# Will this change to a Trainium2 kernel pass its check?

The kernel runs 3 model parts in a row (w2v, aftf, olmo1) on the 8 cores of one Trainium2 chip. It is written with Tile and Bass and kept as a source tree under src/, which a build step joins into one file. The check builds it, runs it in the instruction-level simulator with the race detector on, and compares the outputs with a reference. The source before the change passes.

## The change

~~~diff
--- a/src/aftf/features.py
+++ b/src/aftf/features.py
@@ -3,7 +3,7 @@
 from src.aftf.config import TILES, TOKENS
 class Features:
     def __init__(self, env, space, weights, h, near_t):
-        self.env, self.weights, self.h, self.near_t = env, weights, h, near_t
+        self.env, self.weights, self.h, self.near_t, self.first = env, weights, h, near_t, None
         flat = [P, TOKENS]
         self.heavy, self.held = space.tile(flat, BF16, "heavy"), space.tile(flat, BF16, "heavy_v")
         self.gate, self.gated, self.inv = (space.tile(flat, F32, n) for n in ("gate", "gated", "den_inv"))
@@ -18,7 +18,8 @@
     def _project(self, j, bank):
         ps = self.env.arena.bank(bank, [P, TOKENS], F32, f"aftf_proj{j}")
         for k in range(KT):
-            self.last = self.env.nc.tensor.matmul(ps[:], self.weights.kvq.views[j][:, k, :], self.h[:, :, k, :], start=k == 0, stop=k == KT - 1)
+            last = self.env.nc.tensor.matmul(ps[:], self.weights.kvq.views[j][:, k, :], self.h[:, :, k, :], start=k == 0, stop=k == KT - 1)
+            self.first = self.first or last
         return ps
     def keys(self):
         nc, b, ps = self.env.nc, self.bias[:, 0:1], self._project(0, 3)
--- a/src/olmo1/glu.py
+++ b/src/olmo1/glu.py
@@ -45,10 +45,9 @@
         for block in self.blocks:
             block.done()
         return self.hid
-def down_product(env, blocks, hid, part, t, between={}):
+def down_product(env, blocks, hid, part, t):
     nc, last = env.nc, None
     for c in range(WIDTH // BANK):
-        between.get(c, lambda: None)()
         ps = env.arena.bank(4 * (1 - t % 2) + c, [P, BANK], F32, "down_ps")
         for i in range(HID_TILES):
             w = blocks[i // 2].view[:, i % 2, c * BANK : (c + 1) * BANK]
--- a/src/schedule.py
+++ b/src/schedule.py
@@ -101,7 +101,7 @@
     f.biases()
     rest.step(6)
     f.keys()
-    env.stream.more(3, f.last)
+    env.stream.more(3, f.first)
     f.values()
     f.turn_keys()
     f.denominator()
@@ -127,7 +127,7 @@
     m.biases()
     warm(env, 4, 2.5)
     fold.step(16)
-    env.stream.more(5, m.up(0))
+    env.stream.more(4, m.up(0))
     for i in range(1, aftf_config.HID_TILES):
         fold.step(4)
         m.up(i)
@@ -161,10 +161,9 @@
     space, hid, res, part = state
     parts = [part, space.tile([P, olmo1_config.WIDTH], BF16, "part1")]
     finish.send_share(env, lands, parts[0], 0)
-    sent = []
-    glu.down_product(env, weights.down, hid, parts[1], 1, {3: lambda: sent.append(finish.add_shares(env, lands, res, 0))})
+    glu.down_product(env, weights.down, hid, parts[1], 1)
     finish.send_share(env, lands, parts[1], 1)
-    finish.store(env, lands, sent[0], 0)
-    warm(env, 4, 2.2)
+    finish.store(env, lands, finish.add_shares(env, lands, res, 0), 0)
+    warm(env, 6, 1.5)
     finish.store(env, lands, finish.add_shares(env, lands, res, 1), 1)
 
--- a/src/w2v/attend.py
+++ b/src/w2v/attend.py
@@ -7,8 +7,8 @@
 from src.w2v.mixing import Mixing
 from src.w2v.qkv import Heads, Projection
 PROJECT = [
-    *(("C", 0), ("N", 0), ("T", 0), ("T", 1), ("C", 1), ("N", 1), ("W", 0.8), ("C", 2), ("T", 2), ("T", 3), ("B",), ("N", 2), ("C", 3), ("W", 0.8)),
-    *(("Q", 0, 0), ("K", 0, 0), ("V", 0, 0), ("T", 4), ("N", 3), ("C", 4), ("L",), ("N", 4), ("Q", 0, 1), ("K", 0, 1), ("T", 5), ("V", 0, 1)),
+    *(("C", 0), ("N", 0), ("T", 0), ("T", 1), ("C", 1), ("N", 1), ("W", 0.8), ("C", 2), ("L",), ("T", 2), ("T", 3), ("B",), ("N", 2), ("C", 3), ("W", 0.8)),
+    *(("Q", 0, 0), ("K", 0, 0), ("V", 0, 0), ("T", 4), ("N", 3), ("C", 4), ("N", 4), ("Q", 0, 1), ("K", 0, 1), ("T", 5), ("V", 0, 1)),
     *(("T", 6), ("M", 2), ("Q", 1, 0), ("M", 2), ("K", 1, 0), ("T", 7), ("M", 2), ("V", 1, 0), ("T", 8), ("M", 2), ("R", 0, 0), ("T", 9), ("M", 2)),
     *(("M", 2), ("Q", 1, 1), ("M", 2), ("M", 2), ("K", 1, 1), ("M", 2), ("M", 2), ("V", 1, 1)),
 ]
@@ -46,7 +46,7 @@
         "N": entry.norm,
         "W": lambda us: warm(env, 7, us),
         "B": proj.fold,
-        "L": lambda: env.stream.more(13, entry.stats.last),
+        "L": lambda: env.stream.more(15, entry.stats.last),
         "T": entry.turn,
         "Q": lambda s, c: proj.queries_or_keys(0, s, c),
         "K": lambda s, c: proj.queries_or_keys(1, s, c),
~~~

## Review

The diff changes counts and anchors of env.stream.more in src/schedule.py and src/w2v/attend.py. This search starts from that call: where is more defined, which other places call it, and where is the stream object built?

~~~text
$ grep -rnE 'stream\.more|def more|Stream\(|stats\.last|f\.last|\.between|between=|down_product' src
src/olmo1/glu.py:48:def down_product(env, blocks, hid, part, t, between={}):
src/schedule.py:38:        env.stream = Stream(env, env.arena.space("ring").turns(SLOTS, [P, SLOT], BF16, "slot"))
src/schedule.py:58:    def more_loads():
src/schedule.py:104:    env.stream.more(3, f.last)
src/schedule.py:130:    env.stream.more(5, m.up(0))
src/schedule.py:156:    last = glu.down_product(env, olmo1.down, hid, part, 0)
src/schedule.py:165:    glu.down_product(env, weights.down, hid, parts[1], 1, {3: lambda: sent.append(finish.add_shares(env, lands, res, 0))})
src/common/norm.py:20:        self.last = last
src/common/stream.py:48:    def more(self, count, gate):
src/aftf/features.py:21:            self.last = self.env.nc.tensor.matmul(ps[:], self.weights.kvq.views[j][:, k, :], self.h[:, :, k, :], start=k == 0, stop=k == KT - 1)
src/w2v/mixing.py:20:    def more_banks(self):
src/w2v/attend.py:49:        "L": lambda: env.stream.more(13, entry.stats.last),
src/w2v/entry.py:18:        return self.stats.last
~~~

The search showed more defined at src/common/stream.py line 48, three callers with 13, f.last with 3 and m.up(0) with 5, and the Stream built at src/schedule.py line 38. This read follows that definition: what do count and gate do?

~~~text
$ cat -n src/common/stream.py | sed -n '1,75p'
1	from src.common.arena import SLOTS
2	from src.common.base import BF16, P
3	from src.common.order import wait_for
4	SLOT = 4096
5	class Block:
6	    def __init__(self, stream, srcs):
7	        self.stream, self.srcs, self.views, self.slot, self.over = stream, srcs, None, None, False
8	        assert all(s.shape[0] == P for s in srcs) and sum(s.shape[1] * s.shape[2] for s in srcs) <= SLOT
9	    @property
10	    def view(self):
11	        (one,) = self.views
12	        return one
13	    def done(self):
14	        self.stream.release(self)
15	def fetch(env, sem, tile, transfers, queue=None, behind=None):
16	    with env.tc.tile_critical(name="fetch", done={(sem, 16 * len(transfers)): [tile]}):
17	        wait_for(env, env.tc.active_crit_inst, behind)
18	        for dst, src in transfers:
19	            (queue or env.nc.sync).dma_start(dst, src).then_inc(sem, 16)
20	class Stream:
21	    def __init__(self, env, slots):
22	        self.env, self.slots, self.blocks, self.loaded, self.freed = env, slots, [], 0, 0
23	        self.sems = [env.tc.alloc_semaphore(f"slot{i}") for i in range(SLOTS)]
24	        self.gate, self.paused = None, True
25	    def plan(self, loads):
26	        new = [Block(self, src if isinstance(src, list) else [src]) for src in loads]
27	        self.blocks += new
28	        return new
29	    def fill(self, upto):
30	        while self.loaded < min(upto, len(self.blocks)):
31	            block = self.blocks[self.loaded]
32	            slot, at, block.views = self.slots(), 0, []
33	            block.slot = slot
34	            for src in block.srcs:
35	                _, k, n = src.shape
36	                block.views.append(slot[:, at : at + k * n].rearrange("p (k n) -> p k n", k=k))
37	                at += k * n
38	            fetch(self.env, self.sems[self.loaded % SLOTS], slot, list(zip(block.views, block.srcs)), behind=self.gate)
39	            self.loaded += 1
40	    def release(self, block):
41	        block.over = True
42	        while self.freed < len(self.blocks) and self.blocks[self.freed].over:
43	            self.freed += 1
44	        if not self.paused:
45	            self.fill(self.freed + SLOTS)
46	    def pause(self):
47	        self.paused = True
48	    def more(self, count, gate):
49	        self.gate = gate
50	        assert self.loaded + count <= self.freed + SLOTS
51	        self.fill(self.loaded + count)
52	    def resume(self, gate):
53	        self.paused, self.gate = False, gate
54	        self.fill(self.freed + SLOTS)
55	def row_tiles(w):
56	    return w[:, :].rearrange("(k p) n -> p k n", p=P)
57	def row_runs(w):
58	    return w[:, :].rearrange("(p k) n -> p k n", p=P)
~~~

Stream.more stores the gate for later fills, asserts loaded plus count at most freed plus SLOTS (line 50), and fills slots; SLOTS is imported from src/common/arena.py. This read follows that import: how large is the ring, and where does it lie?

~~~text
$ cat -n src/common/arena.py | sed -n '1,75p'
1	from math import prod
2	from concourse import mybir
3	from src.common.base import KIB
4	SLOT_BYTES = 8 * KIB
5	SLOTS = 16
6	ZONES = dict(hold=11 * KIB, lands=24 * KIB + 512, work=44 * KIB, ring=SLOTS * SLOT_BYTES)
7	LIMIT = 207 * KIB + 768
8	ALIGN = 32
9	BANK_BYTES = 2 * KIB
10	class Arena:
11	    def __init__(self, stack, tc):
12	        assert sum(ZONES.values()) <= LIMIT, sum(ZONES.values())
13	        self.sbuf = stack.enter_context(tc.sbuf_pool(name="arena", bufs=1))
14	        self.psum = stack.enter_context(tc.psum_pool(name="banks", bufs=1))
15	        self.base, at = {}, 0
16	        for name, size in ZONES.items():
17	            self.base[name] = at
18	            at += size
19	    @staticmethod
20	    def base_of_slot(n):
21	        return n * SLOT_BYTES
22	    def space(self, zone, skip=0, size=None):
23	        end = self.base[zone] + (ZONES[zone] if size is None else skip + size)
24	        assert end <= self.base[zone] + ZONES[zone]
25	        return Space(self, zone, self.base[zone] + skip, end)
26	    def bank(self, number, shape, dtype, name):
27	        assert number * BANK_BYTES + prod(shape[1:]) * mybir.dt.size(dtype) <= 8 * BANK_BYTES
28	        return self.psum.tile(shape, dtype, name=name, offset=number * BANK_BYTES)
29	    def banks(self, numbers, shape, dtype, name):
30	        return Turns(lambda i: self.bank(numbers[i % len(numbers)], shape, dtype, name))
31	class Turns:
32	    def __init__(self, make):
33	        self.make, self.count = make, 0
34	    def __call__(self):
35	        self.count += 1
36	        return self.make(self.count - 1)
37	class Space:
38	    def __init__(self, arena, zone, at, end):
39	        self.arena, self.zone, self.at, self.end = arena, zone, at, end
40	    def _take(self, shape, dtype):
41	        at, size = self.at, prod(shape[1:]) * mybir.dt.size(dtype)
42	        self.at += -(-size // ALIGN) * ALIGN
43	        assert self.at <= self.end, f"{self.zone}: {self.at - self.end} bytes too many"
44	        return at
45	    def tile(self, shape, dtype, name):
46	        return self.arena.sbuf.tile(shape, dtype, name=name, offset=self._take(shape, dtype))
47	    def turns(self, n, shape, dtype, name):
48	        places = [self._take(shape, dtype) for _ in range(n)]
49	        return Turns(lambda i: self.arena.sbuf.tile(shape, dtype, name=name, offset=places[i % n]))
50	    def sub(self, size):
51	        at = self.at
52	        self.at += -(-size // ALIGN) * ALIGN
53	        assert self.at <= self.end
54	        return Space(self.arena, self.zone, at, self.at)
55	    def over(self):
56	        return Space(self.arena, self.zone, self.at, self.end)
~~~

Two of the three callers of more and the down_product call at line 165 lie in src/schedule.py, as the first search showed. This read of that file asks: which stages run before the calls?

~~~text
$ cat -n src/schedule.py | sed -n '22,101p'
22	from src.olmo1 import config as olmo1_config
23	from src.olmo1 import entry, finish, glu
24	from src.olmo1 import loads as olmo1_loads
25	from src.olmo1.fold import Fold
26	from src.w2v import config as w2v_config
27	from src.w2v import loads as w2v_loads
28	from src.w2v import output, own
29	from src.w2v.attend import attend
30	from src.w2v.config import FULL, NEXT, OWN, REST
31	def run(tc, ins, outs):
32	    with ExitStack() as st:
33	        env = Env(tc, tc.nc, ins, outs)
34	        env.arena = Arena(st, tc)
35	        env.hold = env.arena.space("hold")
36	        st.enter_context(tc.manual_schedule(engines={ENG.PE, ENG.SP, ENG.Activation, ENG.DVE}))
37	        env.consts, env.cols = Consts(env), Columns()
38	        env.stream = Stream(env, env.arena.space("ring").turns(SLOTS, [P, SLOT], BF16, "slot"))
39	        plan = env.stream.plan
40	        weights = (
41	            w2v_loads.Weights(plan(w2v_loads.loads(ins))),
42	            aftf_loads.Weights(plan(aftf_loads.loads(ins))),
43	            olmo1_loads.Weights(plan(olmo1_loads.loads(ins))),
44	        )
45	        lands = FirstLands(env)
46	        with session(env, lands, 3):
47	            state = first_part(env, weights, lands)
48	        lands = SecondLands(env)
49	        with session(env, lands, 5):
50	            state = second_part(env, weights, lands, state)
51	        lands = LastLands(env)
52	        with session(env, lands, 4):
53	            last_part(env, weights[2], lands, state)
54	def first_part(env, weights, lands):
55	    arena, (w2v, aftf, _) = env.arena, weights
56	    side = arena.space("lands", skip=12 * 1024)
57	    held = {}
58	    def more_loads():
59	        env.cols.load(env, env.hold, 6, "w2v", w2v_config.VECTORS, env.nc.gpsimd)
60	        env.cols.load(env, env.hold, 7, "rest", aftf_config.VECTORS + olmo1_config.VECTORS, env.nc.gpsimd)
61	        held["near"] = Near(env, side)
62	        held["rows"] = own.load_rows(env, side)
63	    attend(env, more_loads, w2v, lands.mix)
64	    env.cols.turn(env, "w2v")
65	    env.cols.turn(env, "rest")
66	    near = held["near"]
67	    near.exponentials()
68	    tail = arena.space("work")
69	    z = tail.tile([P, KT, OWN], F32, "w2v_z")
70	    h2 = tail.tile([P, KT, OWN], BF16, "w2v_h2")
71	    y = env.hold.tile([P, KT, OWN], BF16, "y0")
72	    next_hids, rest_hids = tail.sub(1024), tail.sub(1024)
73	    scratch = tail.over()
74	    zb = scratch.tile([P, KT, OWN], BF16, "w2v_zb")
75	    res = own.residual(env, scratch, *held["rows"])
76	    warm(env, 4, 3.0)
77	    own.out_project(env, w2v.w_o, lands.mix, res, z, zb)
78	    full_hids = scratch.sub(1536)
79	    own.norm(env, scratch, z, zb, h2)
80	    acc = Accumulators(env, (5, 6, 7), OWN, "w2v_acc")
81	    def mlp(js, cols, banks, space, release):
82	        b_up = (env.cols.tiles["w2v"], env.cols["w2v_b_up"])
83	        return Pass(env, w2v.mlp, h2, b_up, acc, banks, space, js, cols, release)
84	    mlp(range(0, FULL), slice(0, OWN), (0, 1, 2), full_hids, True).run()
85	    own.add_bias(env, z)
86	    mlp(range(FULL, 8), NEXT, (0, 1, 2), next_hids, False).run()
87	    env.stream.pause()
88	    rest = mlp(range(FULL, 8), REST, (0, 1), rest_hids, True)
89	    output.add_up(env, acc, z, y, NEXT)
90	    x, a = y[:, :, NEXT], tail.over()
91	    load = tables.switch(env, tables.LOGEXP)
92	    norm = aftf_own.first_norm(env, a, x)
93	    h = a.tile([P, KT, 64], BF16, "aftf_h")
94	    mix = a.tile([P, aftf_config.TOKENS], BF16, "aftf_mix")
95	    norm.mean()
96	    norm.variance(load, then=tables.GELU)
97	    aftf_own.gather_norm(env, norm, h, lands.h1)
98	    rest.step(4)
99	    near.turn()
100	    f = Features(env, a.over(), aftf, lands.h1, near.turned)
101	    f.biases()
~~~

The ring holds 16 slots of 8 KiB (lines 4-6), and base_of_slot at line 20 suggests other tiles placed over ring slots; src/schedule.py showed attend at line 63 and pause at 87. This search follows base_of_slot: which lines use it, or open a ring space, or pass a skip?

~~~text
$ grep -rnE 'base_of_slot|"ring"|skip=|SLOT_BYTES|stream\.(pause|resume|plan|release|fill)|\.done\(\)|\.last\b' src
src/olmo1/glu.py:46:            block.done()
src/schedule.py:38:        env.stream = Stream(env, env.arena.space("ring").turns(SLOTS, [P, SLOT], BF16, "slot"))
src/schedule.py:39:        plan = env.stream.plan
src/schedule.py:56:    side = arena.space("lands", skip=12 * 1024)
src/schedule.py:87:    env.stream.pause()
src/schedule.py:104:    env.stream.more(3, f.last)
src/schedule.py:150:    env.stream.resume(first)
src/common/norm.py:20:        self.last = last
src/common/arena.py:4:SLOT_BYTES = 8 * KIB
src/common/arena.py:6:ZONES = dict(hold=11 * KIB, lands=24 * KIB + 512, work=44 * KIB, ring=SLOTS * SLOT_BYTES)
src/common/arena.py:20:    def base_of_slot(n):
src/common/arena.py:21:        return n * SLOT_BYTES
src/common/arena.py:22:    def space(self, zone, skip=0, size=None):
src/common/stream.py:14:        self.stream.release(self)
src/common/mlp.py:41:            block.done()
src/aftf/mlp.py:23:            self.weights.up.done()
src/aftf/mlp.py:32:            self.weights.down.done()
src/aftf/own.py:28:            block.done()
src/aftf/features.py:21:            self.last = self.env.nc.tensor.matmul(ps[:], self.weights.kvq.views[j][:, k, :], self.h[:, :, k, :], start=k == 0, stop=k == KT - 1)
src/aftf/features.py:38:        self.weights.kvq.done()
src/w2v/own.py:34:    env.stream.resume(last)
src/w2v/own.py:36:        block.done()
src/w2v/attend.py:27:    work, ring = env.arena.space("work"), env.arena.space("ring", skip=env.arena.base_of_slot(8))
src/w2v/attend.py:31:    env.stream.fill(1)
src/w2v/attend.py:49:        "L": lambda: env.stream.more(13, entry.stats.last),
src/w2v/attend.py:62:    weights.qkv.done()
src/w2v/entry.py:18:        return self.stats.last
~~~

The two hunks in src/w2v/attend.py move the L step and raise its count to 15. This read of that file asks: what do the steps before and after L do, and where is the memory of entry and projection placed?

~~~text
$ cat -n src/w2v/attend.py | sed -n '1,80p'
1	from src.common import tables
2	from src.common.base import BF16, CORES, P
3	from src.common.warm import warm
4	from src.w2v.config import OWN
5	from src.w2v.entry import Entry
6	from src.w2v.maxima import Maxima
7	from src.w2v.mixing import Mixing
8	from src.w2v.qkv import Heads, Projection
9	PROJECT = [
10	    *(("C", 0), ("N", 0), ("T", 0), ("T", 1), ("C", 1), ("N", 1), ("W", 0.8), ("C", 2), ("T", 2), ("T", 3), ("B",), ("N", 2), ("C", 3), ("W", 0.8)),
11	    *(("Q", 0, 0), ("K", 0, 0), ("V", 0, 0), ("T", 4), ("N", 3), ("C", 4), ("L",), ("N", 4), ("Q", 0, 1), ("K", 0, 1), ("T", 5), ("V", 0, 1)),
12	    *(("T", 6), ("M", 2), ("Q", 1, 0), ("M", 2), ("K", 1, 0), ("T", 7), ("M", 2), ("V", 1, 0), ("T", 8), ("M", 2), ("R", 0, 0), ("T", 9), ("M", 2)),
13	    *(("M", 2), ("Q", 1, 1), ("M", 2), ("M", 2), ("K", 1, 1), ("M", 2), ("M", 2), ("V", 1, 1)),
14	]
15	MIX_FIRST = [
16	    *(("E", 0, 0, 0), ("R", 0, 1), ("E", 0, 0, 1), ("M", 2), ("E", 0, 0, 2), ("M", 2), ("E", 0, 0, 3), ("M", 2), ("E", 0, 0, 4), ("M", 2)),
17	    *(("E", 0, 1, 0), ("M", 2), ("S", 0, 0), ("E", 0, 1, 1), ("M", 2), ("F", 0, 0), ("S", 0, 1), ("R", 1, 0)),
18	    *(("E", 0, 1, 2), ("M", 2), ("F", 0, 1), ("E", 0, 1, 3), ("M", 2), ("E", 0, 1, 4), ("M", 2), ("M", 2), ("S", 0, 2)),
19	]
20	MIX_SECOND = [
21	    *(("E", 1, 0, 0), ("F", 0, 2), ("S", 0, 3), ("E", 1, 0, 1), ("R", 1, 1), ("F", 0, 3), ("S", 0, 4), ("E", 1, 0, 2), ("F", 0, 4)),
22	    *(("E", 1, 0, 3), ("E", 1, 0, 4), ("E", 1, 1, 0), ("S", 1, 0), ("E", 1, 1, 1), ("F", 1, 0), ("S", 1, 1), ("E", 1, 1, 2), ("F", 1, 1)),
23	    *(("E", 1, 1, 3), ("E", 1, 1, 4), ("S", 1, 2), ("S", 1, 3), ("F", 1, 2), ("S", 1, 4), ("F", 1, 3), ("F", 1, 4)),
24	]
25	def attend(env, more_loads, weights, own):
26	    tables.switch(env, tables.LOGEXP)
27	    work, ring = env.arena.space("work"), env.arena.space("ring", skip=env.arena.base_of_slot(8))
28	    entry = Entry(env, ring)
29	    warm(env, 7, 4.5)
30	    entry.load(0, 2)
31	    env.stream.fill(1)
32	    entry.load(2, 5)
33	    heads = Heads(env, work)
34	    proj = Projection(env, ring, weights.qkv, entry.h, heads)
35	    proj.load()
36	    more_loads()
37	    mix = work.tile([P, CORES, OWN], BF16, "mix")
38	    maxima = Maxima(env, work, heads)
39	    mixing = Mixing(env, work, heads, proj.bias[:, 2:3], mix)
40	    def step(*names):
41	        for name in names:
42	            kind, *at = name
43	            steps[kind](*at)
44	    steps = {
45	        "C": entry.statistics,
46	        "N": entry.norm,
47	        "W": lambda us: warm(env, 7, us),
48	        "B": proj.fold,
49	        "L": lambda: env.stream.more(13, entry.stats.last),
50	        "T": entry.turn,
51	        "Q": lambda s, c: proj.queries_or_keys(0, s, c),
52	        "K": lambda s, c: proj.queries_or_keys(1, s, c),
53	        "V": proj.values,
54	        "M": maxima.step,
55	        "R": maxima.rows,
56	        "E": mixing.exponentials,
57	        "S": mixing.sums,
58	        "F": mixing.turn,
59	    }
60	    for name in PROJECT:
61	        step(name)
62	    weights.qkv.done()
63	    for name in MIX_FIRST:
64	        step(name)
65	    mixing.more_banks()
66	    for name in MIX_SECOND:
67	        step(name)
68	    env.links.scatter([(own[:], mix[:])], "R p S a -> S p R a")
~~~

The first search showed src/w2v/entry.py line 18 returning self.stats.last, which is the gate of the L step. This read of that file asks: which tiles does entry hold, where do they lie, and on which step does stats.last get its value?

~~~text
$ cat -n src/w2v/entry.py | sed -n '1,70p'
1	from src.common.base import ALU, BF16, D, KT, P
2	from src.common.norm import RowStats
3	from src.common.stream import fetch
4	from src.w2v.config import EPS, TILES, TOKENS
5	class Entry:
6	    def __init__(self, env, space):
7	        self.env = env
8	        self.x = [space.tile([P, 2, D], BF16, f"x_rows{i}") for i in range(TILES // 2)]
9	        self.h = space.tile([P, KT, TOKENS], BF16, "h_all")
10	        self.stats, self.columns = RowStats(env, space, 2, 3), {}
11	        self.turned = env.arena.banks((0, 1), [P, KT, P], BF16, "turned")
12	    def load(self, first, last):
13	        x = self.env.ins["w2v_x"][:, :].rearrange("(i t p) d -> i p t d", p=P, t=2)
14	        for i, tile in list(enumerate(self.x))[first:last]:
15	            fetch(self.env, self.env.tc.alloc_semaphore(f"x_rows{i}"), tile, [(tile[:], x[i])])
16	    def statistics(self, pair):
17	        self.columns[2 * pair], self.columns[2 * pair + 1] = self.stats(self.x[pair], EPS)
18	        return self.stats.last
19	    def norm(self, pair):
20	        for t in (2 * pair, 2 * pair + 1):
21	            x, (mean, rstd) = self.x[pair][:, t % 2, :], self.columns.pop(t)
22	            self.env.nc.vector.tensor_scalar(x, x, mean, rstd, ALU.subtract, ALU.mult)
23	    def turn(self, t):
24	        nc, x, ps = self.env.nc, self.x[t // 2][:, t % 2, :], self.turned()
25	        for k in range(KT):
26	            nc.tensor.transpose(ps[:, k, :], x[:, k::KT], self.env.consts.identity[:])
27	        dst = self.h[:, :, t * P : (t + 1) * P]
28	        nc.scalar.copy(dst, ps[:])
~~~

src/w2v/attend.py lines 27-34 place Entry and Projection from ring slot 8, under slots that L fills. Hazards: slots 14-15 over live tiles, SP blocked behind them, unloaded olmo1 views, lost orders in finish. Which sizes and tiles decide slots 13-15?

~~~text
$ grep -rnE '^(D|KT|P|TILES|TOKENS|OWN|CORES|HEADS|KIB|WIDTH|BANK|HID_TILES|FULL|EPS)\b.*=|^[A-Z_, ]+ = .*[0-9]|space\.(tile|turns|sub)|self\.bias\b|proj\.bias' src
src/olmo1/config.py:2:TOKENS = 256
src/olmo1/config.py:4:WIDTH = 2048
src/olmo1/config.py:6:HID = 1024
src/olmo1/config.py:7:HID_TILES = HID // P
src/olmo1/config.py:8:OWN = 64
src/olmo1/config.py:10:EPS = 1e-6
src/olmo1/config.py:11:OUT = 256
src/olmo1/config.py:12:PAIR = 2 * P
src/olmo1/config.py:13:VECTORS = ["olmo1_g_m"]
src/olmo1/fold.py:7:        self.second = space.turns(4, [P, PAIR], BF16, "fold_second")
src/olmo1/finish.py:7:    res = space.tile([P, ROW_TILES, OUT], BF16, "olmo_res")
src/olmo1/glu.py:7:        self.hid = space.tile([P, HID_TILES, TOKENS], BF16, "olmo_hid")
src/olmo1/glu.py:8:        self.silus = [space.tile([P, TOKENS], F32, f"silu{i}") for i in range(2)]
src/olmo1/entry.py:6:    unit = space.tile([P, KT, OWN], BF16, "olmo_unit")
src/schedule.py:155:    part = space.tile([P, olmo1_config.WIDTH], BF16, "part0")
src/schedule.py:162:    parts = [part, space.tile([P, olmo1_config.WIDTH], BF16, "part1")]
src/common/norm.py:11:        self.stats = space.turns(turns, [P, pair, 2, stats], F32, "row_stats")
src/common/norm.py:12:        self.mv = space.turns(turns, [P, pair, aggr], F32, "row_mv")
src/common/norm.py:13:        self.rstd = space.turns(turns, [P, pair], F32, "row_rstd")
src/common/norm.py:25:        self.env, self.z, self.zb, self.eps, self.n, self.gain, self.bias = env, z, zb, eps, z.shape[2], gain, bias
src/common/norm.py:29:        self.c = space.tile(wide, F32, f"{name}_centred")
src/common/norm.py:30:        self.cg = self.c if gain is None else space.tile(wide, F32, f"{name}_gained")
src/common/norm.py:31:        self.sq = space.tile(wide, BF16, f"{name}_square")
src/common/norm.py:32:        self.rstd = space.tile([P, self.n], F32, f"{name}_rstd")
src/common/norm.py:61:        for k in range(KT if self.bias is not None else 0):
src/common/norm.py:63:                nc.scalar.activation(out[:, k, :], out[:, k, :], ACT.Identity, bias=self.bias[:, k : k + 1])
src/common/norm.py:65:                nc.vector.tensor_scalar(out[:, k, :], out[:, k, :], self.bias[:, k : k + 1], None, ALU.add)
src/common/base.py:3:P = 128
src/common/base.py:4:CORES = 8
src/common/base.py:5:D = 1024
src/common/base.py:6:KT = D // P
src/common/base.py:15:BANK = 512
src/common/base.py:16:KIB = 1024
src/common/arena.py:4:SLOT_BYTES = 8 * KIB
src/common/arena.py:5:SLOTS = 16
src/common/arena.py:6:ZONES = dict(hold=11 * KIB, lands=24 * KIB + 512, work=44 * KIB, ring=SLOTS * SLOT_BYTES)
src/common/arena.py:7:LIMIT = 207 * KIB + 768
src/common/arena.py:8:ALIGN = 32
src/common/arena.py:9:BANK_BYTES = 2 * KIB
src/common/stream.py:4:SLOT = 4096
(123 lines in all)
~~~

The Projection built at src/w2v/attend.py line 34 takes its space from ring after Entry, and line 39 hands proj.bias to mixing. This read of src/w2v/qkv.py, imported at line 8 there, asks: which tiles does it put there?

~~~text
$ cat -n src/w2v/qkv.py | sed -n '1,75p'
1	from src.common.base import ACT, ALU, BANK, BF16, F32, KT, P
2	from src.common.stream import fetch
3	from src.w2v.config import CHUNKS, E, HEADS, SEG_TILES, TILES, TOKENS
4	class Heads:
5	    def __init__(self, env, space):
6	        nc = env.nc
7	        self.q = space.tile([P, HEADS, TOKENS], BF16, "q_heads")
8	        self.k = space.tile([P, HEADS, TOKENS], BF16, "k_heads")
9	        self.v = space.tile([P, TILES, HEADS, E + 1], BF16, "v_heads")
10	        for h in range(HEADS):
11	            other = self.other(h)
12	            nc.vector.memset(self.q[other, h, :], 0.0)
13	            nc.vector.memset(self.k[other, h, :], 0.0)
14	            nc.gpsimd.memset(self.k[other.start : other.start + 1, h, :], 1.0)
15	        nc.vector.memset(self.v[:, :, :, E : E + 1], 1.0)
16	    @staticmethod
17	    def own(h):
18	        return slice(E * h, E * h + E)
19	    @staticmethod
20	    def other(h):
21	        return slice(E * (1 - h), E * (1 - h) + E)
22	class Projection:
23	    def __init__(self, env, space, block, h, heads):
24	        self.env, self.h, self.heads, self.block = env, h, heads, block
25	        self.w = [space.tile([P, KT, P], BF16, f"qkv_gained{j}") for j in range(3)]
26	        self.bias = env.hold.tile([P, 3], F32, "qkv_bias")
27	        self.ps = env.arena.banks((2, 3), [P, BANK], F32, "qk_ps")
28	        self.vps = env.arena.banks((4,), [P, BANK // P, P], F32, "v_ps")
29	    def load(self):
30	        env = self.env
31	        self.gain, self.shift = (env.hold.tile([P, KT], BF16, f"norm_{n}") for n in "gb")
32	        self.rows = env.hold.tile([3, P], BF16, "qkv_bias_rows")
33	        order = "(p k) -> p k"
34	        for tile, name in ((self.gain, "w2v_g_a"), (self.shift, "w2v_b_a")):
35	            fetch(env, env.tc.alloc_semaphore(name), tile, [(tile[:], env.ins[name][:].rearrange(order, p=P))], env.nc.scalar)
36	        biases = [(self.rows[j : j + 1, :], env.ins[f"w2v_b_{n}"][:].unsqueeze(0)) for j, n in enumerate("qkv")]
37	        fetch(env, env.tc.alloc_semaphore("w2v_b_qkv"), self.rows, biases, env.nc.scalar)
38	    def fold(self):
39	        env, nc, g, shift = self.env, self.env.nc, self.gain[:], self.shift
40	        own = env.hold.tile([P, 3], F32, "qkv_own_bias")
41	        turned = env.arena.bank(5, [P, 4], BF16, "bias_turn")
42	        nc.tensor.transpose(turned[:, 0:3], self.rows[:], env.consts.identity[0:3, 0:3])
43	        nc.vector.tensor_copy(own[:], turned[:, 0:3])
44	        ps = env.arena.bank(5, [P, 3], F32, "bias_ps")
45	        for j, w in enumerate(self.block.views):
46	            for k in range(KT):
47	                nc.tensor.matmul(ps[:, j : j + 1], w[:, k, :], shift[:, k : k + 1], start=k == 0, stop=k == KT - 1)
48	        for j, w in enumerate(self.block.views):
49	            eng = nc.gpsimd if j else nc.vector
50	            eng.tensor_tensor(self.w[j][:], w, g.unsqueeze(2).broadcast_to([P, KT, P]), ALU.mult)
51	        nc.vector.tensor_tensor(self.bias[:], ps[:], own[:], ALU.add)
52	    def queries_or_keys(self, j, s, c):
53	        nc, heads, ps = self.env.nc, self.heads, self.ps()
54	        first, last = (s * SEG_TILES + t for t in CHUNKS[c])
55	        at, n, dst = first * P, (last - first) * P, (heads.q, heads.k)[j]
56	        for k in range(KT):
57	            nc.tensor.matmul(ps[:, :n], self.w[j][:, k, :], self.h[:, k, at : at + n], start=k == 0, stop=k == KT - 1)
58	        for hd in range(HEADS):
59	            own = heads.own(hd)
60	            nc.scalar.activation(dst[own, hd, at : at + n], ps[own, :n], ACT.Identity, bias=self.bias[own, j : j + 1])
61	    def values(self, s, c):
62	        nc, heads, ps = self.env.nc, self.heads, self.vps()
63	        first, last = (s * SEG_TILES + t for t in CHUNKS[c])
64	        for t in range(first, last):
65	            for k in range(KT):
66	                nc.tensor.matmul(ps[:, t - first, :], self.h[:, k, t * P : (t + 1) * P], self.w[2][:, k, :], start=k == 0, stop=k == KT - 1)
67	        src = ps[:, : last - first, :].rearrange("p t (h e) -> p t h e", h=HEADS)
68	        nc.scalar.copy(heads.v[:, first:last, :, 0:E], src)
~~~

The greps gave D 1024 and KT 8; Entry's x and h tiles, then RowStats and three gained weights, follow from slot 8. The line list was cut, so TILES did not show. L now precedes C 3 and C 4: does RowStats in src/common/norm.py allocate at each call?

~~~text
$ cat -n src/common/norm.py | sed -n '1,35p'
1	from src.common import tables
2	from src.common.base import ACT, ALU, BF16, D, F32, KT, P
3	from src.common.order import keep_behind
4	def inverse_std(env, out, var, eps):
5	    first = env.nc.scalar.activation(out, var, ACT.Ln, bias=env.consts.eps[eps][: var.shape[0], :])
6	    return first, env.nc.scalar.activation(out, out, ACT.Exp, scale=-0.5)
7	class RowStats:
8	    def __init__(self, env, space, pair, turns):
9	        stats, aggr = env.nc.vector.BN_STATS_DIM, env.nc.vector.BN_AGGR_DIM
10	        self.env, self.pair = env, pair
11	        self.stats = space.turns(turns, [P, pair, 2, stats], F32, "row_stats")
12	        self.mv = space.turns(turns, [P, pair, aggr], F32, "row_mv")
13	        self.rstd = space.turns(turns, [P, pair], F32, "row_rstd")
14	    def __call__(self, x, eps):
15	        nc, stats, mv, rstd = self.env.nc, self.stats(), self.mv(), self.rstd()
16	        for i in range(self.pair):
17	            for h in range(2):
18	                nc.vector.bn_stats(stats[:, i, h, :], x[:, i, h * (D // 2) : (h + 1) * (D // 2)])
19	            last = nc.vector.bn_aggr(mv[:, i, :], stats[:, i].rearrange("p h s -> p (h s)"))
20	        self.last = last
21	        inverse_std(self.env, rstd[:], mv[:, :, 1], eps)
22	        return [(mv[:, i, 0:1], rstd[:, i : i + 1]) for i in range(self.pair)]
23	class FeatureNorm:
24	    def __init__(self, env, space, bank, z, zb, eps, name, gain=None, bias=None):
25	        self.env, self.z, self.zb, self.eps, self.n, self.gain, self.bias = env, z, zb, eps, z.shape[2], gain, bias
26	        wide = [P, KT, self.n]
27	        parts = 2 if self.n > P else 1
28	        self.parts = [slice(i * KT // parts, (i + 1) * KT // parts) for i in range(parts)]
29	        self.c = space.tile(wide, F32, f"{name}_centred")
30	        self.cg = self.c if gain is None else space.tile(wide, F32, f"{name}_gained")
31	        self.sq = space.tile(wide, BF16, f"{name}_square")
32	        self.rstd = space.tile([P, self.n], F32, f"{name}_rstd")
33	        self.stat = lambda what: env.arena.bank(bank, [P, self.n], F32, f"{name}_{what}")
34	    def _average(self, x, what):
35	        out = self.stat(what)
~~~

Lines 11-15 show the tiles made at each call, in three turns over ring bytes, so C 3 and C 4 allocate after L fills slots 1-15. The size was not settled, as BN dimensions did not show. How does Tile treat an explicit offset over a live tile: wait, release, refusal?

~~~text
$ grep -rnE 'overlap.*(tile|release|wait)|(tile|slot).*(overlap|released|release).*(wait|alloc|last|deadlock|order)|deadlock|offset=.*tile' docs
(library or docs, not printed)
~~~

The search pointed to the tile offsets part of docs/trainium-docs/programming-models/02-tile.md, lines 48-61: hand-placed tiles may overlap, and Tile adds waits at the first write. The rest of the rule did not show. This read of lines 40-99 asks: which uses of the tile beneath does that write wait for?

~~~text
$ cat -n docs/trainium-docs/programming-models/02-tile.md | sed -n '40,99p'
(library or docs, not printed)
~~~

Lines 48 and 62 answered: a first write waits for the last use of tiles written earlier on its bytes, and the page tells of compile deadlocks. Left open: finish order, gates f.first and m.up(0), counts after pause. Does the check stop on statistics allocated after L?

## Verdict

1. src/w2v/attend.py moves L from behind C 4 to behind C 2 and raises 13 to 15. After fill(1), L writes slots 1-15; the assert at src/common/stream.py:50 holds, 1+15 <= 0+16.
2. Entry starts at ring slot 8 (attend.py:27-28). Its RowStats lies in the same space (entry.py:10), so under slots that the new L fills. The Tile page says that the first write of a tile placed with offset= waits for the last use of tiles written earlier on its bytes.
3. Before, C 0-4 had all allocated and written their statistics ahead of L, so the loads waited for the statistics.
4. Now C 3 and C 4 come after L. Turns makes a tile at each call (arena.py:34-36, norm.py:15), so their statistics are new tiles on bytes of an already written slot. They wait for that weight block's last use, likely after attention.
5. Attention needs N 3 and N 4, which need those statistics. The loads on nc.sync also wait for x_rows and h_all, whose last uses need C 3 and C 4. This closes a cycle.
6. Slots 14-15 add little. qkv_bias lies in hold (qkv.py:26).
7. Open, weighed lower: f.first, four blocks at m.up(0), and add_shares after down_product; src/olmo1/finish.py was not read.
8. The cycle weighs most: deadlock, likely at build.

Forecast: deadlock.

## The check

~~~text
tile_stack_w2v_aftf_olmo1.py: 40 modules, 1363 lines
E   concourse.bass_interp.DeadlockException: Deadlock detected!
E   Tile slot_354 (needed by I-4958, InstRemoteWaitInc from src/common/stream.py:16) is waiting for a slot of tag 'offset=155136 bytes=8192 bufs=1 align_bytes=32' of pool 'arena' (bufs=1); live tiles on the bytes of that tag's free slots: x_rows2_122, x_rows3_123.
E   If tiles on the same bytes must be live at the same time, give one of them other bytes, for example with offset= or a larger ring window.
Core 0 deadlocked waiting for tile slot slot_354 (space=SB, bytes=1048576, tag=Some("offset=155136 bytes=8192 bufs=1 align_bytes=32_arena_95")) in I-4958
(cores stuck: [0]; every core's waits and its program are in check.log)
1 failed
~~~

## Finding the cause

The build stops: a slot tile at offset 155136 waits, and x_rows2 and x_rows3 are the live tiles on its bytes. To see which instructions hold them, check.log is searched: which instructions name row_stats, qkv_gained and x_rows?

~~~text
$ grep -rnE 'row_stats|row_mv|row_rstd|qkv_gained|x_rows[0-9]|h_all' check.log
19418:I-146:  SP DMACopy out=[sym_ap(x_rows0_120)] in=[sym_ap(w2v_x)] queue=qSPDynamicHW mode=Copy oob_is_err=True cce_op=AluOpType.bypass single_packet=False ant_dge_precooked=True  update:S[x_rows0]+=16 layer=timed_kernel
19421:I-150:  SP DMACopy out=[sym_ap(x_rows1_121)] in=[sym_ap(w2v_x)] queue=qSPDynamicHW mode=Copy oob_is_err=True cce_op=AluOpType.bypass single_packet=False ant_dge_precooked=True  update:S[x_rows1]+=16 layer=timed_kernel
19429:I-161:  SP DMACopy out=[sym_ap(x_rows2_122)] in=[sym_ap(w2v_x)] queue=qSPDynamicHW mode=Copy oob_is_err=True cce_op=AluOpType.bypass single_packet=False ant_dge_precooked=True  update:S[x_rows2]+=16 layer=timed_kernel
19432:I-165:  SP DMACopy out=[sym_ap(x_rows3_123)] in=[sym_ap(w2v_x)] queue=qSPDynamicHW mode=Copy oob_is_err=True cce_op=AluOpType.bypass single_packet=False ant_dge_precooked=True  update:S[x_rows3]+=16 layer=timed_kernel
19435:I-169:  SP DMACopy out=[sym_ap(x_rows4_124)] in=[sym_ap(w2v_x)] queue=qSPDynamicHW mode=Copy oob_is_err=True cce_op=AluOpType.bypass single_packet=False ant_dge_precooked=True  update:S[x_rows4]+=16 layer=timed_kernel
23676:E   Tile slot_354 (needed by I-4958, InstRemoteWaitInc from src/common/stream.py:16) is waiting for a slot of tag 'offset=155136 bytes=8192 bufs=1 align_bytes=32' of pool 'arena' (bufs=1); live tiles on the bytes of that tag's free slots: x_rows2_122, x_rows3_123.
~~~

The review left open the hunks of src/schedule.py at the later more calls and in last_part, whose lines beyond 101 have not been read. This read asks: what order do those lines use?

~~~text
$ cat -n src/schedule.py | sed -n '98,170p'
98	    rest.step(4)
99	    near.turn()
100	    f = Features(env, a.over(), aftf, lands.h1, near.turned)
101	    f.biases()
102	    rest.step(6)
103	    f.keys()
104	    env.stream.more(3, f.first)
105	    f.values()
106	    f.turn_keys()
107	    f.denominator()
108	    f.gates()
109	    f.turn_values()
110	    f.mix(mix[:])
111	    env.links.scatter([(lands.mix1[:], mix[:])], "R p (S a) -> S p R a")
112	    rest.step(6)
113	    o = aftf_own.Own(env, a.over(), x, aftf.w_o, lands.mix1)
114	    o.project()
115	    def finish_rest():
116	        rest.run()
117	        output.add_up(env, acc, z, y, REST)
118	    return o, y, rest, finish_rest
119	def second_part(env, weights, lands, state):
120	    (_, aftf, olmo1), (o, y, rest, finish_rest) = weights, state
121	    fold = Fold(env, o.space, olmo1.glu)
122	    o.second_norm()
123	    flat = "p k t -> p (k t)"
124	    env.links.gather([(lands.h2[:].rearrange("p r k t -> p r (k t)"), o.h[:].rearrange(flat))], "R p f -> S p R f")
125	    finish_rest()
126	    m = SharedMlp(env, o.space.over(), aftf, lands.h2, env.cols["aftf_b_mup"])
127	    m.biases()
128	    warm(env, 4, 2.5)
129	    fold.step(16)
130	    env.stream.more(4, m.up(0))
131	    for i in range(1, aftf_config.HID_TILES):
132	        fold.step(4)
133	        m.up(i)
134	    for i in range(KT):
135	        m.down(i)
136	        fold.step(1)
137	    m.send(lands.share)
138	    warm(env, 2, 4.5)
139	    fold.step(16)
140	    y1 = env.hold.tile([P, KT, 64], BF16, "y1")
141	    m.add_up(lands.share, o.z, y1)
142	    space = env.arena.space("work")
143	    entry.norm_gather(env, space, y1, lands.unit)
144	    y1_rows = to_rows(env, space, 4, y1[:], 64, "y1")
145	    y0_rows = output.turn_rows(env, space, y)
146	    warm(env, 5, 2.0)
147	    fold.step(12)
148	    hidden = glu.Hidden(env, space, olmo1.glu, lands.unit)
149	    first = hidden.first()
150	    env.stream.resume(first)
151	    env.links.gather([(lands.y1, y1_rows[:])], "R t d -> S (R t) d", first)
152	    sent = output.send_rows(env, y0_rows, lands.y0, first)
153	    res = finish.residual(env, space, lands.y1)
154	    hid = hidden.rest()
155	    part = space.tile([P, olmo1_config.WIDTH], BF16, "part0")
156	    last = glu.down_product(env, olmo1.down, hid, part, 0)
157	    env.links.store(sent, [(env.outs[0][:, :], lands.y0)], last)
158	    wait_for(env, env.nc.sync.dma_start(env.outs[1][:, :], lands.y1), last)
159	    return space, hid, res, part
160	def last_part(env, weights, lands, state):
161	    space, hid, res, part = state
162	    parts = [part, space.tile([P, olmo1_config.WIDTH], BF16, "part1")]
163	    finish.send_share(env, lands, parts[0], 0)
164	    glu.down_product(env, weights.down, hid, parts[1], 1)
165	    finish.send_share(env, lands, parts[1], 1)
166	    finish.store(env, lands, finish.add_shares(env, lands, res, 0), 0)
167	    warm(env, 6, 1.5)
168	    finish.store(env, lands, finish.add_shares(env, lands, res, 1), 1)
~~~

The diff moves finish.add_shares behind the second send_share, and src/olmo1/finish.py was not read before the verdict. This read of that file asks: which tiles and banks do send_share, add_shares and store use?

~~~text
$ cat -n src/olmo1/finish.py | sed -n '1,60p'
1	import concourse.bass as bass
2	from src.common.base import ALU, BF16, CORES, F32, P
3	from src.olmo1.config import OUT, ROW_TILES, TOKENS
4	def residual(env, space, y1_rows):
5	    eng = env.nc.sync
6	    col = (eng.partition_id() % 4) * OUT
7	    res = space.tile([P, ROW_TILES, OUT], BF16, "olmo_res")
8	    eng.dma_start(res[:], y1_rows[0:TOKENS, bass.ds(col, OUT)].rearrange("(t p) c -> p t c", p=P))
9	    return res
10	def send_share(env, land, part, t):
11	    env.links.scatter([(land.share[t][:], part[:])], "R p (S c) -> S p R c")
12	def add_shares(env, land, res, t):
13	    nc = env.nc
14	    ps = env.arena.bank(4 + t, [P, OUT], F32, "share_ps")
15	    for r in range(CORES):
16	        nc.tensor.matmul(ps[:], env.consts.identity[:], land.share[t][:, r, :], start=r == 0, stop=r == CORES - 1)
17	    own = land.y2[t][:, 0, :]
18	    nc.vector.tensor_tensor(own, ps[:], res[:, t, :], ALU.add)
19	    return env.links.to_first([(lambda r: land.y2[t][:, r, :] if r else None, own)])
20	def store(env, land, sent, t):
21	    env.links.arrive(sent, [land.y2[t][:]])
22	    dst = env.outs[2][t * P : (t + 1) * P, :].rearrange("p (r c) -> p r c", c=OUT)
23	    env.nc.sync.dma_start(dst, land.y2[t][:])
~~~

Share banks are 4+t and src/olmo1/glu.py's product for t of 1 takes banks 0-3 by the diff, so the reorder shares none of these. Line 130 loads four blocks before line 150 resumes. This search asks: which blocks does the planned w2v list hold?

~~~text
$ grep -rnE 'row_tiles|row_runs|blocks|^class Weights|def loads|return \[|self\.[a-z_]+ = |^[A-Z_]+ = |^FULL|^NEXT|range\(' src/w2v/loads.py
2:from src.common.stream import row_runs, row_tiles
3:def loads(ins):
4:    qkv = [row_runs(ins[f"w2v_w_{n}"]) for n in "qkv"]
5:    w_o = row_tiles(ins["w2v_w_o"])
6:    return [qkv, w_o[:, 0:4, :], w_o[:, 4:8, :], *mlp_loads(ins["w2v_w_up"], ins["w2v_w_down"])]
7:class Weights:
8:    def __init__(self, blocks):
9:        self.qkv, self.w_o, self.mlp = blocks[0], blocks[1:3], blocks[3:]
~~~

Following the three Weights built at src/schedule.py lines 41-43, this read of src/aftf/loads.py asks: how many blocks does aftf plan and in what order do kvq, w_o, up and down stand?

~~~text
$ grep -rnE . src/aftf/loads.py
1:from src.common.stream import row_tiles
2:def loads(ins):
3:    qkv = [row_tiles(ins[f"aftf_w_{n}"]) for n in "kvq"]
4:    w_o = row_tiles(ins["aftf_w_o"])
5:    return [qkv, w_o[:, 0:4, :], w_o[:, 4:8, :], row_tiles(ins["aftf_w_mup"]), row_tiles(ins["aftf_w_mdown"])]
6:class Weights:
7:    def __init__(self, blocks):
8:        self.kvq, self.w_o, self.up, self.down = blocks[0], blocks[1:3], blocks[3], blocks[4]
~~~

For the third list at src/schedule.py line 43, this read of src/olmo1/loads.py asks: how many glu and down blocks are planned and in what order?

~~~text
$ grep -rnE . src/olmo1/loads.py
1:from src.common.stream import row_tiles
2:from src.olmo1.config import HID, HID_TILES, PAIR
3:def loads(ins):
4:    gate, up, down = (row_tiles(ins[f"olmo1_w_{n}"]) for n in ("gate", "up", "down"))
5:    out = []
6:    for b in range(HID // PAIR):
7:        c = slice(b * PAIR, (b + 1) * PAIR)
8:        out += [gate[:, :, c], up[:, :, c]]
9:    return out + [down[:, 2 * i : 2 * i + 2, :] for i in range(HID_TILES // 2)]
10:class Weights:
11:    def __init__(self, blocks):
12:        n = 2 * HID // PAIR
13:        self.glu, self.down = blocks[:n], blocks[n:]
~~~

Line 121 of src/schedule.py gives Fold the olmo1 glu blocks, and fold steps run before and after line 130. This read asks: which views does each step of src/olmo1/fold.py use?

~~~text
$ cat -n src/olmo1/fold.py | sed -n '1,45p'
1	from src.common.base import ACT, ALU, BF16, KT, P
2	from src.olmo1.config import PAIR
3	class Fold:
4	    def __init__(self, env, space, blocks):
5	        self.env, self.blocks = env, blocks
6	        self.units = [(b, k) for b in range(len(blocks)) for k in range(KT)]
7	        self.second = space.turns(4, [P, PAIR], BF16, "fold_second")
8	    def step(self, count):
9	        nc, g = self.env.nc, self.env.cols["olmo1_g_m"]
10	        for b, k in self.units[:count]:
11	            w, part = self.blocks[b].view, self.second()
12	            nc.scalar.activation(part[:], w[:, KT + k, :], ACT.Copy, scale=g[:, KT + k : KT + k + 1])
13	            nc.vector.scalar_tensor_tensor(w[:, k, :], w[:, k, :], g[:, k : k + 1], part[:], ALU.mult, ALU.add)
14	        del self.units[:count]
~~~

Each unit of a step reads one glu view, with KT (8) units per block, so that step(16) takes 16 units; the block number at pause did not show, but line 130 stays likely safe. Can seven early loads below slot 8 and eight behind C 4 remove the cycle?

The build stops at slot_354, offset 155136. Hold, lands and work total 11+24.5+44 KiB, 81408 bytes, so that offset is 73728 = 9*8192 further: ring slot 9, under x_rows2 and x_rows3. The changed L in PROJECT of src/w2v/attend.py, behind C 2, writes slots 1-15 first. C 3 and C 4 then allocate statistics (src/common/norm.py:15), and B first writes qkv_gained (src/w2v/qkv.py:50), on ring bytes from slot 8 onward. These first writes wait for the last use of the weight tiles, while the loads into slots 8 and 9 wait for the x_rows tiles, whose turns need N and C. Slots 1-7 lie below Entry's space (attend.py:27). The moved L set it off; slots 14 and 15 likely did not.

~~~diff
--- a/src/w2v/attend.py
+++ b/src/w2v/attend.py
@@ -7,8 +7,8 @@
 from src.w2v.mixing import Mixing
 from src.w2v.qkv import Heads, Projection
 PROJECT = [
-    *(("C", 0), ("N", 0), ("T", 0), ("T", 1), ("C", 1), ("N", 1), ("W", 0.8), ("C", 2), ("L",), ("T", 2), ("T", 3), ("B",), ("N", 2), ("C", 3), ("W", 0.8)),
-    *(("Q", 0, 0), ("K", 0, 0), ("V", 0, 0), ("T", 4), ("N", 3), ("C", 4), ("N", 4), ("Q", 0, 1), ("K", 0, 1), ("T", 5), ("V", 0, 1)),
+    *(("C", 0), ("N", 0), ("T", 0), ("T", 1), ("C", 1), ("N", 1), ("W", 0.8), ("C", 2), ("L", 7), ("T", 2), ("T", 3), ("B",), ("N", 2), ("C", 3), ("W", 0.8)),
+    *(("Q", 0, 0), ("K", 0, 0), ("V", 0, 0), ("T", 4), ("N", 3), ("C", 4), ("L", 8), ("N", 4), ("Q", 0, 1), ("K", 0, 1), ("T", 5), ("V", 0, 1)),
     *(("T", 6), ("M", 2), ("Q", 1, 0), ("M", 2), ("K", 1, 0), ("T", 7), ("M", 2), ("V", 1, 0), ("T", 8), ("M", 2), ("R", 0, 0), ("T", 9), ("M", 2)),
     *(("M", 2), ("Q", 1, 1), ("M", 2), ("M", 2), ("K", 1, 1), ("M", 2), ("M", 2), ("V", 1, 1)),
 ]
@@ -46,7 +46,7 @@
         "N": entry.norm,
         "W": lambda us: warm(env, 7, us),
         "B": proj.fold,
-        "L": lambda: env.stream.more(15, entry.stats.last),
+        "L": lambda count: env.stream.more(count, entry.stats.last),
         "T": entry.turn,
         "Q": lambda s, c: proj.queries_or_keys(0, s, c),
         "K": lambda s, c: proj.queries_or_keys(1, s, c),
~~~

The build likely orders all tiles: slots 1-7 load behind C 2, and slots 8-15 behind C 4, when statistics and gained weights have been written. The check likely passes; the remaining doubt is in the changed later gates and the moved add_shares.

~~~text
tile_stack_w2v_aftf_olmo1.py: 40 modules, 1363 lines
Relative error of output 0 in the simulator: 3.455e-03
Relative error of output 1 in the simulator: 4.429e-03
Relative error of output 2 in the simulator: 5.473e-03
1 passed
~~~

The fix was run again with one part left out at a time (lines of the changed kernel):
- src/w2v/attend.py:10: needed; without it: E   TypeError: w2v_attend__attend.<locals>.<lambda>() missing 1 required positional argument: 'count'
- src/w2v/attend.py:49: needed; without it: E   TypeError: w2v_attend__attend.<locals>.<lambda>() takes 0 positional arguments but 1 was given

## Why

In src/w2v/attend.py the moved L step put the loads of ring slots 1-15 on nc.sync behind C 2, ahead of B, C 3 and C 4. From slot 8 these bytes also hold x_rows, h_all, row statistics and qkv_gained. By 02-tile.md, an offset= tile's first write waits for the last use of tiles written earlier on its bytes. The build deadlocked: slot_354, at ring slot 9, waited for x_rows2 and x_rows3. Their last uses come after B and C 3, whose first writes of qkv_gained and statistics likely waited for weight tiles loaded later on nc.sync. With slots 8-15 loaded behind C 4 the check passed; no run separates statistics from qkv_gained. In these runs, filling slots from 8 upward ahead of B, C 3 and C 4 failed; behind C 4 it held.

Read before the verdict: src/common/stream.py:1-75, src/common/arena.py:1-75, src/schedule.py:22-101, src/w2v/attend.py:1-80, src/w2v/entry.py:1-70, src/w2v/qkv.py:1-75, src/common/norm.py:1-35, docs/trainium-docs/programming-models/02-tile.md:40-99.
